# Will this change to a Trainium2 kernel pass its check?

The kernel runs 3 model parts in a row (ditxl, bertb, codegen350) on the 8 cores of one Trainium2 chip. It is written with Tile and Bass and kept as a source tree under src/, which a build step joins into one file. The check builds it, runs it in the instruction-level simulator with the race detector on, and compares the outputs with a reference. The source before the change passes.

## The change

~~~diff
--- a/src/main.py
+++ b/src/main.py
@@ -20,6 +20,28 @@
     spec["codegen350_v_past"] = (None, ALL, None, None)
     return spec
 def tile_stack_ditxl_bertb_codegen350_kernel(tc, ins, outs):
+    nc = tc.nc
+    BF, F32 = mybir.dt.bfloat16, mybir.dt.float32
+    with nc.sbuf_tensor("zslab", [128, 4096], BF) as slab, nc.psum_tensor("zps", [128, 512], F32) as ps:
+        a = nc.alloc_sbuf_tensor_at("za", [128, 128], BF, offset=16512)
+        b = nc.alloc_sbuf_tensor_at("zb", [128, 128], BF, offset=16512 + 256)
+        c = nc.alloc_sbuf_tensor_at("zc", [128, 128], F32, offset=16512 + 512)
+        d = nc.alloc_sbuf_tensor_at("zd", [128, 8, 128], BF, offset=16512 + 1024)
+        e = nc.alloc_sbuf_tensor_at("ze", [128, 128], F32, offset=16512 + 1024 + 2048)
+        s1, s2, s3, s4, s5, s6 = (tc.alloc_semaphore(f"zs{i}") for i in range(6))
+        with tc.tile_critical(name="zt"):
+            nc.vector.memset(a[:], 1.0)
+            nc.vector.tensor_copy(b[:], a[:]).then_inc(s1, 1)
+            nc.tensor.wait_ge(s1, 1)
+            nc.tensor.matmul(ps[:, 0:128], a[:], b[:], start=True, stop=True).then_inc(s2, 1)
+            nc.scalar.wait_ge(s2, 1)
+            nc.scalar.copy(c[:], ps[:, 0:128])
+            nc.scalar.mul(e[:], c[:], 2.0).then_inc(s3, 1)
+            nc.gpsimd.wait_ge(s1, 1)
+            nc.gpsimd.remote_dma_broadcast_einops(d[:], b[:], s4, s5, repeat="R p f -> S p R f")
+            nc.vector.wait_ge(s4, 16)
+            nc.vector.tensor_copy(a[:], d[:, 3, :]).then_inc(s6, 1)
+            nc.gpsimd.wait_ge(s5, 16)
     env = Env(tc, ins, outs)
     y0 = ditxl(env)
     env.release()
~~~

## Review

The change puts a raw block of instructions before the first kernel stage in src/main.py, with fixed SBUF offsets from 16512 and six semaphores. What does src/main.py do around that point?

~~~text
$ cat -n src/main.py | sed -n '1,70p'
1	import concourse.bass as bass
2	from concourse import mybir
3	from src.common.env import Env
4	from src.ditxl.layer import ditxl
5	from src.bertb.layer import bertb
6	from src.codegen350.layer import codegen350
7	ALL = ("core_a", "core_b", "hbm")
8	def input_shard_spec():
9	    spec = {}
10	    for n in ("q", "k", "v"):
11	        spec["ditxl_w_" + n] = (None, ALL)
12	        spec["ditxl_b_" + n] = (ALL,)
13	        spec["codegen350_w_" + n] = (None, ALL)
14	    for layer in ("ditxl", "codegen350"):
15	        spec[layer + "_w_up"] = (None, ALL)
16	        spec[layer + "_b_up"] = (ALL,)
17	        spec[layer + "_w_down"] = (ALL, None)
18	    spec["codegen350_w_o"] = (ALL, None)
19	    spec["codegen350_k_past"] = (None, ALL, None, None)
20	    spec["codegen350_v_past"] = (None, ALL, None, None)
21	    return spec
22	def tile_stack_ditxl_bertb_codegen350_kernel(tc, ins, outs):
23	    env = Env(tc, ins, outs)
24	    y0 = ditxl(env)
25	    env.release()
26	    y1 = bertb(env, y0)
27	    env.release()
28	    codegen350(env, y1)
29	    env.release()
30	    env.close()
~~~

Which files of lib/concourse define alloc_sbuf_tensor_at, tile_critical, alloc_semaphore, sbuf_tensor and remote_dma_broadcast_einops?

~~~text
$ grep -rnE 'def (alloc_sbuf_tensor_at|tile_critical|alloc_semaphore|sbuf_tensor|psum_tensor|remote_dma_broadcast\w*|alloc_sbuf_tensor|wait_ge|then_inc)\b' lib/concourse
(library or docs, not printed)
~~~

The library search pointed to bass.py line 811. What does src/common/env.py do to memory and to the broadcast semaphores?

~~~text
$ cat -n src/common/env.py | sed -n '1,80p'
1	import concourse.bass as bass
2	from concourse import mybir
3	from concourse.masks import make_identity
4	from contextlib import ExitStack
5	BF, F32 = mybir.dt.bfloat16, mybir.dt.float32
6	ALU, ACT, AX = mybir.AluOpType, mybir.ActivationFunctionType, mybir.AxisListType
7	GROUPS = [list(range(8))]
8	class Env:
9	    def __init__(self, tc, ins, outs):
10	        self.tc, self.nc, self.ins, self.outs = tc, tc.nc, ins, outs
11	        self.stack, self.layer = ExitStack(), ExitStack()
12	        nc = self.nc
13	        self.pid = nc.partition_id()
14	        self.const = self.stack.enter_context(tc.tile_pool(name="const", bufs=1))
15	        self.ps2 = self.stack.enter_context(tc.tile_pool(name="ps2", bufs=2, space=bass.MemoryType.PSUM))
16	        self.ps1 = self.stack.enter_context(tc.tile_pool(name="ps1", bufs=2, space=bass.MemoryType.PSUM))
17	        c = self.const
18	        self.ident = c.tile([128, 128], BF, name="ident")
19	        make_identity(nc, self.ident[:])
20	        self.ones = c.tile([128, 128], BF, name="ones")
21	        nc.vector.memset(self.ones[:], 1.0)
22	        self.inv = {}
23	        for d in (1152, 768, 1024):
24	            self.inv[d] = c.tile([128, 128], F32, name=f"inv{d}")
25	            nc.vector.memset(self.inv[d][:], 1.0 / d)
26	        self.eps = {}
27	        for e in (1e-6, 1e-5):
28	            self.eps[e] = c.tile([128, 1], F32, name=f"eps{e}".replace("-", "m"))
29	            nc.vector.memset(self.eps[e][:], e)
30	    def rstd(self, out, var, eps):
31	        self.nc.scalar.activation(out, var, ACT.Ln, bias=self.eps[eps][:])
32	        self.nc.scalar.activation(out, out, ACT.Exp, scale=-0.5)
33	    def close(self):
34	        self.stack.close()
35	    def release(self):
36	        self.layer.close()
37	        self.layer = ExitStack()
38	    def big(self, dt=F32, shape=(128, 1024)):
39	        return self.ps2.tile(list(shape), dt, name="big")
40	    def bank(self, shape, dt=F32, tag="bank"):
41	        return self.ps1.tile(list(shape), dt, name=tag)
42	    def columns(self, pool, name, vecs):
43	        nc = self.nc
44	        total = sum(v.shape[0] // 128 for v in vecs)
45	        rows = pool.tile([total, 128], BF, name=name + "_rows")
46	        at = 0
47	        for v in vecs:
48	            n = v.shape[0] // 128
49	            nc.sync.dma_start(rows[at : at + n, :], v.rearrange("(n p) -> n p", p=128))
50	            at += n
51	        ps = self.bank([128, total], BF, tag="stat")
52	        nc.tensor.transpose(ps[:, :total], rows[:], self.ident[:total, :total])
53	        cols = pool.tile([128, total], F32, name=name)
54	        nc.vector.tensor_copy(cols[:], ps[:, :total])
55	        return cols
56	    def gather(self, every, mine, pattern):
57	        self._xchg(every, mine, repeat=pattern)
58	    def alltoall(self, every, mine, pattern):
59	        self._xchg(every, mine, rearrange=pattern)
60	    def _xchg(self, every, mine, **how):
61	        tc = self.tc
62	        with tc.collective(replica_groups=GROUPS, shared_outs=[every], sems=1) as cc:
63	            (recv,) = cc.sems
64	            inc = cc.remote_dma_broadcast_einops(every, mine, remote_sem=recv, **how)
65	            cc.wait_inc(recv, inc, acquire=[every])
66	    def norm_t(self, pool, r, chunks, d, eps, sums=None):
67	        nc = self.nc
68	        C, T = r.shape[1], r.shape[2]
69	        sums = list(range(C)) if sums is None else sums
70	        mean = self.bank([128, T], tag="stat")
71	        for i, k in enumerate(sums):
72	            nc.tensor.matmul(mean[:], self.inv[d][:], r[:, k, :], start=i == 0, stop=i == len(sums) - 1)
73	        c = pool.tile([128, C, T], BF, name="ln_c")
74	        nc.vector.tensor_tensor(c[:], r, mean[:].unsqueeze(1).to_broadcast([128, C, T]), ALU.subtract)
75	        sq = pool.tile([128, C, T], BF, name="ln_sq")
76	        nc.scalar.activation(sq[:], c[:], ACT.Square, scale=float(d) ** -0.5)
77	        var = self.bank([128, T], tag="stat")
78	        for i, k in enumerate(sums):
79	            nc.tensor.matmul(var[:], self.ones[:], sq[:, k, :], start=i == 0, stop=i == len(sums) - 1)
80	        rstd = pool.tile([128, T], F32, name="ln_rstd")
~~~

Env opens pools and writes ident, ones, inv and eps tiles, and lines 62 to 65 take the wait count of the broadcast from the library. Hazards so far: vector overwriting za at diff line 43 while tensor reads it, scalar reading zc after writing it, the literal counts 16, fixed offsets and unwaited semaphores. What does remote_dma_broadcast_einops at bass.py line 811 do with its semaphores, and in which order does it take them?

~~~text
$ cat -n lib/concourse/bass.py | sed -n '780,859p'
(library or docs, not printed)
~~~

Bass.py takes the remote semaphore third and the local one fourth, and leaves the kernel barrier and the allocation barrier at none unless given. Where do the docs speak of bir_kernel_barrier and critical sections?

~~~text
$ grep -rnE 'kernel_barrier|tile_critical|remote_dma_broadcast|alloc_barrier|sbuf_tensor_at|same.engine|race detector' docs
(library or docs, not printed)
~~~

The docs search pointed to programming-models/02-tile.md lines 118 to 170, where Tile puts no waits between the instructions of a critical block, also where both run on one engine. What exactly do entry, body and exit order?

~~~text
$ cat -n docs/trainium-docs/programming-models/02-tile.md | sed -n '112,188p'
(library or docs, not printed)
~~~

02-tile.md lines 118 to 170 showed a body with no waits added between its instructions; line 169 makes its ordering the kernel's duty, and without done= the exit drains cover the body's engines. Which Python files of lib/concourse place tensors with alloc_sbuf_tensor_at or pass bir_kernel_barrier to the remote verb?

~~~text
$ grep -rnE 'alloc_sbuf_tensor_at\(|bir_kernel_barrier|_before_a_wait|ZeroWait|remote_sem_alloc_barrier|sbuf_base' lib/concourse
(library or docs, not printed)
~~~

The search showed that tile.py 994 passes _entry_barrier_wait_once() and that integration.py line 419 passes a kernel barrier if kernel_barrier is set and i is 0; the change gives neither. What does tile.py around lines 2470 to 2510 build as the entry barrier?

~~~text
$ cat -n lib/concourse/tile.py | sed -n '2445,2524p'
(library or docs, not printed)
~~~

The entry barrier of tc.collective is one side of the peer readiness question. What does the collective wrapper at tile.py line 952 do with the increment count that env.py line 65 uses?

~~~text
$ cat -n lib/concourse/tile.py | sed -n '940,1019p'
(library or docs, not printed)
~~~

tile.py lines 2482 to 2486 signal for an entry barrier, and line 994 passes _entry_barrier_wait_once() with a collective send; 1009 takes the count from the trigger. Where does the Bass page say which consecutive instructions need a semaphore?

~~~text
$ grep -rnE 'same engine|own engine|write-after-read|WAR|then_inc\(|needs? (a|no) (wait|semaphore)|unordered' docs/trainium-docs/programming-models/01-bass.md
(library or docs, not printed)
~~~

The search pointed to 01-bass.md line 204. Which orders does the page list there for hazards within and across engines?

~~~text
$ cat -n docs/trainium-docs/programming-models/01-bass.md | sed -n '180,212p'
(library or docs, not printed)
~~~

01-bass.md line 202 requires waits across engines for data dependencies, and line 203 calls waits inside one engine often required. 02-tile.md lines 118 and 169 leave order inside the block to the kernel. Diff line by diff line, no semaphore leads from the matmul reading za to the vector copy overwriting it. Does the check report that pair?

## Verdict

1. The change adds a raw critical block ahead of Env. Before it, Tile ordered the accesses and env.py lines 62 to 65 sent through tc.collective. 02-tile.md line 118 says Tile adds no waits between the instructions of such a body, and line 169 leaves their order to the kernel.
2. Heaviest hazard, za: the matmul on tensor reads a after s1, and its completion increments s2. Scalar waits for s2 and increments s3, for which nothing in the block waits. Vector later overwrites a after s4 >= 16. The send that feeds s4 waits for s1 on gpsimd, on each core, so neither it nor s4 follows the matmul. The write and the read are unordered: this should fire.
3. Same engine: vector memset then copy of a, and scalar copy then mul of c, have no wait between them. 01-bass.md line 203 says such waits are often required; open, and of the same class.
4. Peer readiness: tile.py line 2486 puts a kernel barrier on the first entry signal, and line 994 passes the entry-barrier wait with a collective send. The raw send names neither. Open; it likely could give a semaphore race.
5. Counts: 16 for s4 and s5 was not confirmed by a read line. This stays open.
6. Memory: the five tensors span 16512 to 16512 + 1024 + 2048 + 512 = 20096. The start of zslab was not read, so placement is open. Later pools are likely ordered by the exit drain of 02-tile.md line 121.
7. Step 2 decides: data race.

Forecast: data race.

## The check

~~~text
tile_stack_ditxl_bertb_codegen350.py: 5 modules, 648 lines
E   concourse.bass_interp.WorkerRaceCondition: Worker process crashed during simulation: 1 (exit code 1), 2 (exit code 1), 3 (exit code 1), 4 (exit code 1), 5 (exit code 1), 6 (exit code 1), 7 (exit code 1), 8 (exit code 1)
E   Worker 1 raised bass_rust.RaceCondition: Single-core race (core 0)
E   READ(timed_kernel/za_94) without proper synchronization with prior op WRITE(timed_kernel/za_94) which is DVE instruction #1, but this READ is only synchronized with DVE instructions through #0.
E   Prior Instruction I-101 : DVE Memset out=[dt.bfloat16@timed_kernel/za_94_set:[[128, 128], [1, 128]]] mode=Const constant=16256  layer=timed_kernel
E   Current Instruction I-102 : DVE TensorCopy out=[dt.bfloat16@timed_kernel/zb_95_set:[[128, 128], [1, 128]]] in=[dt.bfloat16@timed_kernel/za_94_set:[[128, 128], [1, 128]]]  update:S[zs0]++1 layer=timed_kernel
E   Prior WRITE AP: PhysicalAccessPattern(ap=[[128, 128], [1, 128]], offset=0, dtype=dt.bfloat16, dynamic_ap_info=None, memref='timed_kernel/za_94', memsetref='timed_kernel/za_94_set', shape_register=None, bass_ap=None)
E   Current READ AP: PhysicalAccessPattern(ap=[[128, 128], [1, 128]], offset=0, dtype=dt.bfloat16, dynamic_ap_info=None, memref='timed_kernel/za_94', memsetref='timed_kernel/za_94_set', shape_register=None, bass_ap=None)
E   Shadow view of prior WRITE:4
E   Shadow view of current READ:4
E   Prior Instruction Traceback:
E     File "test_sim_stack_ditxl_bertb_codegen350.py", line 1161, in test_tile_stack_ditxl_bertb_codegen350
E       _rtest()
E     File "test_sim_stack_ditxl_bertb_codegen350.py", line 867, in test_tile_stack_ditxl_bertb_codegen350
E       _ret = tile_stack_ditxl_bertb_codegen350_kernel(tc, ins, outs)
E     File "src/main.py:33, in tile_stack_ditxl_bertb_codegen350_kernel
E       nc.vector.memset(a[:], 1.0)
E   Current Instruction Traceback:
E     File "test_sim_stack_ditxl_bertb_codegen350.py", line 1161, in test_tile_stack_ditxl_bertb_codegen350
E       _rtest()
E     File "test_sim_stack_ditxl_bertb_codegen350.py", line 867, in test_tile_stack_ditxl_bertb_codegen350
E       _ret = tile_stack_ditxl_bertb_codegen350_kernel(tc, ins, outs)
E     File "src/main.py:34, in tile_stack_ditxl_bertb_codegen350_kernel
E       nc.vector.tensor_copy(b[:], a[:]).then_inc(s1, 1)
E   caused by RuntimeError: in instruction I-102: OpDebugInfo(OpDebugInfoData { op_name: None, tensorizer_id: None, filename: Some("tile_stack_ditxl_bertb_codegen350.py"), lineno: Some(630), bass_funcname: Some("tile_stack_ditxl_bertb_codegen350_kernel"), kernel_name: Some("test_tile_stack_ditxl_bertb_codegen350:timed_kernel"), 
E   (The other workers' errors are in this exception's `raised`, and on stderr.)
1 failed
~~~

## Finding the cause

The check did not name the tensor and vector pair; it stopped earlier, at src/main.py lines 33 and 34, where DVE reads za with no wait on its memset. The earlier search pointed to integration.py lines 384 and 419 for raw remote sends. How does raw library code order its first send and wait for the counts?

~~~text
$ cat -n lib/concourse/kernels/custom_comms/integration.py | sed -n '374,436p'
(library or docs, not printed)
~~~

Lines 412 to 427 of integration.py showed a local semaphore waited by gpsimd, with the first signal carrying a kernel barrier if kernel_barrier is set. The barrier is left for a message that names it. This patch treats the missing waits inside the block. Does the check then accept the body, or does it name the send or its counts?

The message names a READ of za by DVE TensorCopy I-102 (src/main.py line 34) not synchronized with the WRITE by DVE Memset I-101 (line 33). The copy is known to follow DVE only through instruction 0. Both stand in tc.tile_critical, where 02-tile.md line 118 says Tile adds no wait even within one engine, and the change put none. The same omission lies in two further places: the scalar mul reads c right behind the scalar copy that writes it, and the last vector copy writes a while no semaphore that vector waits for follows the matmul reading a. The patch counts the memset on s6 and the scalar copy on s3, and makes vector wait for s2 before the last copy.

~~~diff
--- a/src/main.py
+++ b/src/main.py
@@ -30,15 +30,18 @@
         e = nc.alloc_sbuf_tensor_at("ze", [128, 128], F32, offset=16512 + 1024 + 2048)
         s1, s2, s3, s4, s5, s6 = (tc.alloc_semaphore(f"zs{i}") for i in range(6))
         with tc.tile_critical(name="zt"):
-            nc.vector.memset(a[:], 1.0)
+            nc.vector.memset(a[:], 1.0).then_inc(s6, 1)
+            nc.vector.wait_ge(s6, 1)
             nc.vector.tensor_copy(b[:], a[:]).then_inc(s1, 1)
             nc.tensor.wait_ge(s1, 1)
             nc.tensor.matmul(ps[:, 0:128], a[:], b[:], start=True, stop=True).then_inc(s2, 1)
             nc.scalar.wait_ge(s2, 1)
-            nc.scalar.copy(c[:], ps[:, 0:128])
+            nc.scalar.copy(c[:], ps[:, 0:128]).then_inc(s3, 1)
+            nc.scalar.wait_ge(s3, 1)
             nc.scalar.mul(e[:], c[:], 2.0).then_inc(s3, 1)
             nc.gpsimd.wait_ge(s1, 1)
             nc.gpsimd.remote_dma_broadcast_einops(d[:], b[:], s4, s5, repeat="R p f -> S p R f")
+            nc.vector.wait_ge(s2, 1)
             nc.vector.wait_ge(s4, 16)
             nc.vector.tensor_copy(a[:], d[:, 3, :]).then_inc(s6, 1)
             nc.gpsimd.wait_ge(s5, 16)
~~~

The reported race on za should go away, and no race between the compute instructions of the block is likely left. The raw send still names no kernel barrier, and its counts of 16 are unconfirmed, so a failure there is possible; otherwise the check likely passes.

~~~text
tile_stack_ditxl_bertb_codegen350.py: 5 modules, 651 lines
Relative error of output 0 in the simulator: 2.429e-03
Relative error of output 1 in the simulator: 5.664e-03
Relative error of output 2 in the simulator: 7.348e-03
1 passed
~~~

The fix was run again with one part left out at a time (lines of the changed kernel):
- src/main.py:33: needed; without it: E   concourse.bass_interp.WorkerRaceCondition: Worker process crashed during simulation: 1 (exit code 1), 2 (exit code 1), 3 (exit code 1), 4 (exit code 1), 5 (exit code 1), 6 (exit code 1), 7 (exit c
- src/main.py:38: needed; without it: E   concourse.bass_interp.WorkerRaceCondition: Worker process crashed during simulation: 1 (exit code 1), 2 (exit code 1), 4 (exit code 1), 5 (exit code 1), 7 (exit code 1), 8 (exit code 1)
- src/main.py:42: needed; without it: E   concourse.bass_interp.WorkerRaceCondition: Worker process crashed during simulation: 1 (exit code 1), 2 (exit code 1), 4 (exit code 1), 5 (exit code 1), 7 (exit code 1), 8 (exit code 1)

## Why

In src/main.py the change puts raw instructions in tc.tile_critical, where, as 02-tile.md states, Tile adds no waits between the body's instructions, even when they share an engine. The RaceCondition names DVE's TensorCopy reading za without synchronization with DVE's Memset of za. Two more waits were missing: before the scalar mul that reads zc, and before the vector copy that overwrites za, which the matmul reads. The patch that added all three orders passed. With any one of its parts left out, the run ended in WorkerRaceCondition; the printed lines of those three runs name no racing pair. In these runs, the block failed when any of these three orders lacked its semaphore wait and held with all three, while the source before the change had no tile_critical block and passed.

Read before the verdict: src/main.py:1-70, src/common/env.py:1-80, lib/concourse/bass.py:780-859, docs/trainium-docs/programming-models/02-tile.md:112-188, lib/concourse/tile.py:2445-2524, lib/concourse/tile.py:940-1019, docs/trainium-docs/programming-models/01-bass.md:180-212.
